# Will this change to a Trainium2 kernel pass its check?

The kernel runs 3 model parts in a row (ditxl, bertb, codegen350) on the 8 cores of one Trainium2 chip. It is written with Tile and Bass and kept as a source tree under src/, which a build step joins into one file. The check builds it, runs it in the instruction-level simulator with the race detector on, and compares the outputs with a reference. The source before the change passes.

## The change

~~~diff
--- a/src/bertb/qkv.py
+++ b/src/bertb/qkv.py
@@ -14,11 +14,12 @@
     k.dve.tensor_copy(t.b_cols[:], ps).then_inc(s.bc_dve, 1)
 def fixed(k):
     t, s, dve = k.t, k.s, k.dve
+    dve.memset(t.d_hid[64:, 4, :], 0.0).then_inc(s.bf_dve, 1)
     dve.wait_ge(s.op1_act, 6)
     for v in (t.b_qT0, t.b_qT1, t.b_kT0, t.b_kT1):
         dve.memset(v[64:128, :], 0.0).then_inc(s.bf_dve, 1)
     dve.memset(t.b_vA[:, :, :, c.E : c.E + 1], 1.0).then_inc(s.bf_dve, 1)
-    dve.wait_ge(s.bf_dve, 4)
+    dve.wait_ge(s.bf_dve, 5)
     for v in (t.b_kT0, t.b_kT1):
         dve.memset(v[c.AUG : c.AUG + 1, :], 1.0).then_inc(s.bf_dve, 1)
 def hand_over(k, p):
@@ -43,9 +44,9 @@
     into = lambda out: out.rearrange("p (i s b) -> p i s b", s=8, i=c.NT)
     ps = [k.bank(b)[:, : c.T] for b in BANKS]
     act.wait_ge(s.bc_dve, 1)
-    act.wait_ge(s.bf_dve, 7)
+    act.wait_ge(s.bf_dve, 8)
     dve.wait_ge(s.bc_dve, 1)
-    dve.wait_ge(s.bf_dve, 7)
+    dve.wait_ge(s.bf_dve, 8)
     act.wait_ge(s.bq_pe, 1)
     dve.wait_ge(s.bq_pe, 2)
     for h in range(2):
--- a/src/codegen350/ff.py
+++ b/src/codegen350/ff.py
@@ -19,19 +19,15 @@
     k.act.wait_ge(s.cf_pe, 1)
     for m in range(4):
         k.act.activation(t.c_hid[:, m, :], ps[:, m, :], ACT.Gelu_apprx_tanh, bias=t.b_cols[:, 62 + m : 63 + m]).then_inc(s.cf_act, 1)
-def share_start(k):
-    t, s, pe = k.t, k.s, k.pe
-    pe.wait_ge(s.cl_dve, 13)
-    for a in range(2):
-        o, at = k.bank(SHARE[a])[: c.B, :], slice(512 * a, 512 * a + 512)
-        pe.matmul(o, t.c_fr[:], t.c_bdn[:, at], start=True, stop=False, skip_group_check=True)
-        for i in range(4):
-            pe.matmul(o[:, 128 * i : 128 * i + 128], t.c_xm[:, (4 * a + i) % c.XC, :], t.ident[:], start=False, stop=False, skip_group_check=True)
+def own(k):
+    t = k.t
+    for arm in k.dve.switch_core_id(n=128):
+        k.dve.tensor_copy(t.c_xo[:], t.c_x[:, arm.logical % 8 % c.XC, :]).then_inc(k.s.cl_dve, 1)
 def share_down(k, a):
     o, at = k.bank(SHARE[a])[: c.B, :], slice(512 * a, 512 * a + 512)
     k.pe.wait_ge(k.s.cf_act, 4)
     for m in range(4):
-        k.pe.matmul(o, k.t.c_hid[:, m, :], k.t.c_wdn[:, m, at], start=False, stop=False, skip_group_check=True)
+        k.pe.matmul(o, k.t.c_hid[:, m, :], k.t.c_wdn[:, m, at], start=m == 0, stop=False, skip_group_check=True)
 def share(k):
     t, s, pe, act, dve = k.t, k.s, k.pe, k.act, k.dve
     pe.wait_ge(s.cs_dve, 10)
@@ -52,9 +48,12 @@
 def finish(k):
     t, s, pe, dve, pool = k.t, k.s, k.pe, k.dve, k.pool
     ps = k.bank(SUM)[: c.B, :128]
+    pe.wait_ge(s.cl_dve, 13)
+    pe.matmul(ps, t.c_xo[:], t.ident[:], start=True, stop=False)
+    pe.matmul(ps, t.ones[0:1, : c.B], t.c_bdn[:], start=False, stop=False)
     pe.wait_ge(s.x_part, exchange.RECV)
     for r in range(8):
-        last = pe.matmul(ps, t.ident[: c.B, : c.B], t.c_pr[:, r, :], start=r == 0, stop=r == 7)
+        last = pe.matmul(ps, t.ident[: c.B, : c.B], t.c_pr[:, r, :], start=False, stop=r == 7)
     last.then_inc(s.cf_pe, 1)
     dve.wait_ge(s.cf_pe, 4)
     dve.tensor_copy(t.c_blk[:], ps).then_inc(s.cf_dve, 1)
--- a/src/codegen350/plan.py
+++ b/src/codegen350/plan.py
@@ -9,7 +9,7 @@
         at,
         ("c_rot", [128, 128], BF, f, z), ("c_rot4", [128, 4, 128], BF, f, z), ("c_swap", [128, 64, 2], BF, f, z), ("c_row", [1, 2, 128], F32, f, z), ("c_cs", [1, 2, 16], BF, f, z),
         ("c_one", [1, 1], F32, f, z), ("c_csc", [128, 2], F32, f, z), ("c_hrow", [1, 2, 128], BF, f, z),
-        ("c_first", [128, 1], F32, f, z), ("c_fr", [1, B], BF, f, z), ("c_bdn", [1, D], BF, f, z),
+        ("c_bdn", [1, 128], BF, f, z),
     )
 def key(at, i, first):
     return run(at, (f"c_k{i}", CACHE, BF, first, "cattn"))
@@ -35,7 +35,7 @@
         ("c_z", [64, 2, B], BF, "cqkv", "cattn"), ("c_sb", [128, 2, B], BF, "cattn", "cattn"), ("c_nm", [B, 2], F32, "cattn", "cattn"),
         ("c_nmax", [B, 2], BF, "cattn", "cattn"), ("c_mrow", [1, 2, B], BF, "cattn", "cattn"), ("c_p", [128, 4, B], BF, f, "cattn"),
         ("c_ps", [128, 2, B], F32, "cattn", "cattn"), ("c_dd", [128, 2, B], F32, "cattn", "cattn"), ("c_u", [64, 2, B], F32, "cattn", "cattn"), ("c_mix", [128, 2, B], BF, "cattn", "cout"),
-        ("c_hid", [128, 4, B], BF, "cattn", "cout"), ("c_xm", x, BF, "cqkv", "cout"), ("c_part", [B, D], BF, "cout", "cout"),
+        ("c_hid", [128, 4, B], BF, "cattn", "cout"), ("c_xo", h, BF, "cqkv", "cout"), ("c_part", [B, D], BF, "cout", "cout"),
         ("c_pr", [B, 8, 128], BF, "cqkv", "cout"), ("c_blk", [B, 128], BF, "cout", "cout"), ("c_y", [B, 8, 128], BF, "cqkv", "cout"),
     )
 
--- a/src/codegen350/qkv.py
+++ b/src/codegen350/qkv.py
@@ -23,9 +23,6 @@
     t, m = k.t, ln(k)
     variance(k, m, 1), scaled(k, m, 1)
     affine(k, m, 1, t.c_hT[:], t.b_cols[:, 46:54], t.b_cols[:, 54:62], [j % c.XC for j in range(c.KC)])
-def own(k):
-    t = k.t
-    k.dve.tensor_scalar(t.c_xm[:], t.c_x[:], t.c_first[:], None, ALU.mult).then_inc(k.s.cl_dve, 1)
 def products(k):
     t, s, pe, dve, act = k.t, k.s, k.pe, k.dve, k.act
     for i, n in enumerate("qkv"):
--- a/src/codegen350/rot.py
+++ b/src/codegen350/rot.py
@@ -1,10 +1,4 @@
 from src.common.kernel import ALU
-def ranks(k):
-    t, s, dve = k.t, k.s, k.dve
-    for arm in dve.switch_core_id(n=128):
-        one = 1.0 if arm.logical % 8 == 0 else 0.0
-        dve.memset(t.c_first[:], one).then_inc(s.cr_dve, 1)
-        dve.memset(t.c_fr[:], one).then_inc(s.cr_dve, 1)
 def masks(k):
     t, s, dve = k.t, k.s, k.dve
     for out, value in (
@@ -15,7 +9,7 @@
 def rows(k):
     t, s, dve = k.t, k.s, k.dve
     dve.wait_ge(s.rows_c, 48)
-    dve.wait_ge(s.cr_dve, 10)
+    dve.wait_ge(s.cr_dve, 8)
     for h in range(2):
         for odd in range(2):
             at = slice(64 * h + odd, 64 * h + 32, 2)
@@ -23,7 +17,7 @@
             dve.tensor_scalar(t.c_row[:, 1, at], t.c_cs[:, 1, :], -1.0 if odd else 1.0, None, ALU.mult).then_inc(s.cr_dve, 1)
 def rotation(k, bank):
     t, s, dve, pe = k.t, k.s, k.dve, k.pe
-    pe.wait_ge(s.cr_dve, 18)
+    pe.wait_ge(s.cr_dve, 16)
     ps = k.bank(bank)[:, 0:2]
     for i in range(2):
         last = pe.matmul(ps[:, i : i + 1], t.c_row[:, i, :], t.c_one[:], start=True, stop=True)
@@ -33,16 +27,16 @@
     dve.tensor_copy(t.c_csc[:], ps).then_inc(s.cr_dve, 1)
     dve.tensor_copy(t.c_swap[:, :, 0], pairs[:, :, 1]).then_inc(s.cr_dve, 1)
     dve.tensor_copy(t.c_swap[:, :, 1], pairs[:, :, 0]).then_inc(s.cr_dve, 1)
-    dve.wait_ge(s.cr_dve, 21)
+    dve.wait_ge(s.cr_dve, 19)
     dve.tensor_scalar(t.c_swap[:], t.c_swap[:], t.c_csc[:, 1:2], None, ALU.mult).then_inc(s.cr_dve, 1)
-    dve.wait_ge(s.cr_dve, 22)
+    dve.wait_ge(s.cr_dve, 20)
     swapped = t.c_swap[:].rearrange("p a two -> p (a two)")
     dve.scalar_tensor_tensor(t.c_rot[:], t.ident[:], t.c_csc[:, 0:1], swapped, ALU.mult, ALU.add).then_inc(s.cr_dve, 1)
-    dve.wait_ge(s.cr_dve, 23)
+    dve.wait_ge(s.cr_dve, 21)
     for i in range(4):
         h, r = i // 2, i % 2
         dve.tensor_copy(t.c_rot4[:, i, 64 * r : 64 * r + 64], t.c_rot[:, 64 * h : 64 * h + 64]).then_inc(s.cr_dve, 1)
 def zeros(k):
     k.dve.memset(k.t.c_p[:], 0.0).then_inc(k.s.cr_dve, 1)
-COLUMNS, ROT = 19, 27
+COLUMNS, ROT = 17, 25
 
--- a/src/common/exchange.py
+++ b/src/common/exchange.py
@@ -2,7 +2,7 @@
 RECV = 16
 SENT = 16
 TO0 = 4
-LAST = {"sent": 3, "sent_m1": 1, "sent_mix": 2, "sent_h2": 3, "sent_h2b": 3, "sent_hand": 2, "sent_bmix": 1, "sent_hc": 1, "sent_ff": 6, "sent_x1": 1, "sent_pair": 1}
+LAST = {"sent": 2, "sent_m1": 1, "sent_m2": 1, "sent_mix": 2, "sent_h2": 3, "sent_h2b": 3, "sent_hand": 2, "sent_bmix": 1, "sent_hc": 1, "sent_ff": 6, "sent_x1": 1, "sent_pair": 1}
 def all_sent(k, engine):
     for name, n in LAST.items():
         engine.wait_ge(getattr(k.s, name), n * SENT)
--- a/src/common/sems.py
+++ b/src/common/sems.py
@@ -1,6 +1,6 @@
 from src.common.stream import NAMES as STREAM
 COMMON = (
-    "su_pool su_fix enda got0 got1 end end2 late_q late_u late_f late_v sent sent_m1 sent_mix sent_h2 sent_h2b sent_hand sent_bmix sent_hc sent_ff sent_x1 sent_pair sent0 own0 sent1 "
+    "su_pool su_fix enda got0 got1 end end2 late_q late_u late_f late_v sent sent_m1 sent_m2 sent_mix sent_h2 sent_h2b sent_hand sent_bmix sent_hc sent_ff sent_x1 sent_pair sent0 own0 sent1 "
     "own1 sent2 own2 at_pe at_max at_row at_exp at_pv at_mix"
 ).split()
 DITXL = (
--- a/src/ditxl/down.py
+++ b/src/ditxl/down.py
@@ -2,6 +2,7 @@
 from src.common.kernel import ALU
 from src.common.stream import landed
 from src.ditxl import config as c
+from src.ditxl.qkv import FIXED
 BANKS = ((0, 4, 5), (2, 3, 1))
 SUM_BANKS = ((6, 7, 6), (3, 6, 7))
 def down(k, u, first, last_chunk):
@@ -10,16 +11,18 @@
         if u == 0:
             landed(k, pe, "d_wdn")
             pe.wait_ge(s.op1_act, 6)
+            pe.wait_ge(s.bf_dve, 1)
+            pe.wait_ge(s.su_fix, FIXED)
         else:
             dve.wait_ge(s.sent_ff, 3 * exchange.SENT)
     for m in range(first, last_chunk):
         if m >= 3:
             pe.wait_ge(s.dn_dve, 9 * u + m - 2)
         ps = k.bank(BANKS[u][m % 3])[:, :384]
-        for j, n in enumerate(c.CHUNKS):
+        for j in range(5):
             if m == 0:
                 pe.wait_ge(s.up_act, 5 * u + j + 1)
-            mm = pe.matmul(ps, t.d_wdn[:n, j, 128 * m : 128 * m + 128], t.d_hid[:n, j, :], start=j == 0, stop=j == 4)
+            mm = pe.matmul(ps, t.d_wdn[:, j, 128 * m : 128 * m + 128], t.d_hid[:, j, :], start=j == 0, stop=j == 4)
         mm.then_inc(s.dn_pe, 1)
         dve.wait_ge(s.dn_pe, 9 * u + m + 1)
         dve.tensor_copy(t.d_part[:, :, m, :], ps.rearrange("p (s l) -> p s l", s=8)).then_inc(s.dn_dve, 1)
--- a/src/ditxl/heads.py
+++ b/src/ditxl/heads.py
@@ -30,5 +30,6 @@
     pe.wait_ge(s.qv_act, 2)
     attn.second_half(
         k, a, {("T0", 0): lambda: mod.second_sums(k, bank), ("T0", 1): lambda: mod.second_rest(k, bank),
-               ("T0", 3): lambda: (columns.second_biases(k), mod.second_rows(k, bank)), ("row1",): lambda: pe.wait_ge(s.md_dve, 9)})
+               ("T0", 3): lambda: (columns.second_biases(k), mod.second_rows(k, bank)), ("row1",): lambda: pe.wait_ge(s.md_dve, 9),
+               **{("T1", 2 + i): lambda i=i: mod.second_sum(k, a.o_banks[0], i) for i in range(4)}})
 
--- a/src/ditxl/mod.py
+++ b/src/ditxl/mod.py
@@ -42,13 +42,15 @@
     dve.wait_ge(s.md_pe, pe_at + 2)
     dve.tensor_copy(out[:], ps[:n, :128]).then_inc(s.md_dve, 1)
     k.pool.wait_ge(s.md_dve, dve_at + 2)
-def total(k, bank, n, every, sem, dve_at):
+def total(k, bank, n, every, sem, dve_at, senders=range(8)):
     t, s, pe = k.t, k.s, k.pe
-    pe.wait_ge(sem, exchange.RECV)
-    pe.wait_ge(s.md_dve, dve_at + 2)
-    for r in range(8):
+    if senders[0] == 0:
+        pe.wait_ge(sem, exchange.RECV)
+        pe.wait_ge(s.md_dve, dve_at + 2)
+    for r in senders:
         last = pe.matmul(k.bank(bank)[:, :n], every[:, r, :], t.ident_f[:n, :n], start=r == 0, stop=r == 7)
-    last.then_inc(s.md_pe, 1)
+    if senders[-1] == 7:
+        last.then_inc(s.md_pe, 1)
 def first(k, bank):
     t, ps = k.t, k.bank(bank)
     sums(k, ps, t.d_wm1, range(c.M1), "d_wm1")
@@ -83,11 +85,13 @@
 def second_rows(k, bank):
     t = k.t
     rows(k, k.bank(bank), c.M2, t.d_m2, t.d_m2r, 4, 7)
-    exchange.gather(k, t.d_m2a[:], t.d_m2r[:], k.s.x_m2, "R b f -> S b R f")
-def second_total(k, bank):
+    exchange.gather(k, t.d_m2a[:], t.d_m2r[:], k.s.x_m2, "R b f -> S b R f", k.s.sent_m2)
+def second_sum(k, bank, i):
+    if i == 0:
+        k.pe.wait_ge(k.s.at_mix, 2)
+    total(k, bank, c.M2, k.t.d_m2a, k.s.x_m2, 7, range(2 * i, 2 * i + 2))
+def second_values(k, bank):
     t, s, dve = k.t, k.s, k.dve
-    k.pe.wait_ge(s.at_mix, 2)
-    total(k, bank, c.M2, t.d_m2a, s.x_m2, 7)
     b = t.d_cols
     dve.wait_ge(s.md_pe, 7)
     dve.wait_ge(s.co_dve, 3)
--- a/src/ditxl/qkv.py
+++ b/src/ditxl/qkv.py
@@ -7,12 +7,12 @@
 def fixed(k):
     t, s, pool = k.t, k.s, k.pool
     todo = [(t.d_vA[:, :, :, c.E : c.E + 1], 1.0)] + [(v[64:128, :], 0.0) for v in (t.d_qT0, t.d_kT0, t.d_qT1, t.d_kT1)]
-    todo += [(v[c.AUG : c.AUG + 1, :], 1.0) for v in (t.d_kT0, t.d_kT1)]
+    todo += [(v[c.AUG : c.AUG + 1, :], 1.0) for v in (t.d_kT0, t.d_kT1)] + [(t.d_wdn[64:, 4, :], 0.0)]
     pool.wait_ge(s.su_pool, 9)
     for i, (out, value) in enumerate(todo):
         pool.wait_ge(s.su_fix, i)
         pool.memset(out, value).then_inc(s.su_fix, 1)
-FIXED = 7
+FIXED = 8
 def tokens(k):
     t, s, pe = k.t, k.s, k.pe
     pe.wait_ge(s.w_q, 16)
--- a/src/main.py
+++ b/src/main.py
@@ -17,6 +17,7 @@
         spec[layer + "_b_up"] = (ALL,)
         spec[layer + "_w_down"] = (ALL, None)
     spec["bertb_w_up"], spec["bertb_b_up"], spec["bertb_w_down"] = (None, "hbm"), ("hbm",), ("hbm", None)
+    spec["codegen350_b_down"] = (ALL,)
     spec["codegen350_w_o"] = (ALL, None)
     spec["codegen350_k_past"] = (None, ALL, None, None)
     spec["codegen350_v_past"] = (None, ALL, None, None)
--- a/src/plan.py
+++ b/src/plan.py
@@ -46,8 +46,8 @@
 LOADED = {"late_f": {"c_wdn", "c_wo"}, "late_v": {"c_v0", "c_v1", "c_v2", "c_v3"}}
 LATE = LOADED["late_f"] | LOADED["late_v"]
 NEW = {"c_nmax", "c_mrow", "c_ps", "c_dd", "c_u", "c_mix", "c_part"}
-SUM = {"c_pr", "c_blk", "c_y", "ident"}
-FIRST = {n for n, *_ in PLAN} - LATE - NEW - SUM | {"ident"}
-SECOND = NEW | LATE | {"c_sb", "c_nm", "c_p", "c_xm", "c_z", "c_v", "c_hid", "c_hrow", "c_fr", "c_bdn", "c_pr", "ones", "ident"}
+SUM = {"c_pr", "c_blk", "c_y", "c_xo", "c_bdn", "ones", "ident"}
+FIRST = {n for n, *_ in PLAN} - LATE - NEW - SUM | {"ident", "ones", "c_xo", "c_bdn"}
+SECOND = NEW | LATE | {"c_sb", "c_nm", "c_p", "c_z", "c_v", "c_hid", "c_hrow", "c_pr", "ones", "ident"}
 SECOND |= {"d_wdn", "d_hid", "d_part", "d_pr1", "d_mod", "d_r", "d_y", "d_out"}
 
--- a/src/schedule.py
+++ b/src/schedule.py
@@ -35,7 +35,7 @@
     heads.run(k)
     oproj.send_mix(k)
     own.own_rows(k, 6)
-    mod.second_total(k, 4)
+    mod.second_values(k, 4)
     own.residual(k, 6)
     oproj.turn(k, 0), oproj.project(k, 0)
     bqkv.columns(k, 7)
@@ -46,6 +46,7 @@
     oproj.project(k, 1, 1)
     k.pe.wait_ge(k.s.op0_act, 5)
     keys.turns(k, 0, (6, 7, 3))
+    warm(k, 4, 5)
     up.up(k, 0, 0, 2)
     oproj.ln2_start(k, 1)
     keys.turned(k, k.pe, 3)
@@ -57,12 +58,10 @@
     down.residual(k, 0)
     down.down(k, 0, 0, 3), down.send(k, 0, 0)
     down.down(k, 0, 3, 6), down.send(k, 0, 1)
-    down.down(k, 0, 6, 7)
+    down.down(k, 0, 6, 9)
     down.total(k, 0, 0), bqkv.hand_over(k, 0)
-    down.down(k, 0, 7, 8)
-    down.total(k, 0, 1), bqkv.hand_over(k, 1)
-    down.down(k, 0, 8, 9), down.send(k, 0, 2)
-    rot.ranks(k), rot.masks(k), rot.rows(k)
+    down.total(k, 0, 1), bqkv.hand_over(k, 1), down.send(k, 0, 2)
+    rot.masks(k), rot.rows(k)
     up.late(k, 0, 1), up.gelu(k, 1, 0, 1)
     k.act.preload_act_table_set("natural_log_exp_and_others")
     rot.rotation(k, 3)
@@ -105,7 +104,6 @@
     down.send(k, 1, 0), down.send(k, 1, 1)
     down.down(k, 1, 6, 7)
     keys.turned(k, k.pe, 8)
-    down.residual(k, 1)
 def codegen350(k):
     cqkv.ln_start(k)
     down.down(k, 1, 7, 8)
@@ -119,7 +117,7 @@
     k.pe.wait_ge(k.s.ro_act, 2)
     cqkv.products(k)
     keys.back(k, 9, 5), keys.back(k, 11, 1)
-    cqkv.own(k)
+    cff.own(k), down.residual(k, 1)
     k.act.preload_act_table(ACT.Gelu_apprx_tanh)
     k.pe.wait_ge(k.s.dn_dve, 17)
     cff.up(k, 0, 2)
@@ -133,7 +131,6 @@
     down.down(k, 1, 8, 9), down.send(k, 1, 2)
     scores.row(k)
     scores.exps(k)
-    cff.share_start(k)
     k.pe.wait_ge(k.s.dn_dve, 18)
     scores.values(k)
     cff.share_down(k, 0), cff.share_down(k, 1)
--- a/src/stream_order.py
+++ b/src/stream_order.py
@@ -7,6 +7,7 @@
     d.first(k)
     d.second(k)
     b.first(k)
+    wait(s.sent_m2, SENT)
     g.keys(k, 2), g.keys(k, 3)
     wait(s.sent_mix, 2 * SENT)
     b.up(k, 0), b.up(k, 1)
@@ -17,14 +18,13 @@
     g.keys(k, 1)
     wait(s.bo_pe, 3)
     g.qkv(k)
+    wait(s.sent_x1, SENT)
     g.values(k, 2)
-    wait(s.sent_x1, SENT)
+    wait(s.sent_pair, SENT)
     g.values(k, 1)
-    wait(s.sent_pair, SENT)
-    g.values(k, 3)
     wait(s.sent_hc, SENT)
     g.ff(k, 0)
-    g.values(k, 0)
+    g.values(k, 3), g.values(k, 0)
     g.ff(k, 1), g.out(k)
     wait(s.late_v, 64)
 
~~~

## Review

The diff moves the second modulation sum into the heads, adds warm(k, 4, 5) before up.up in src/schedule.py, and reorders down.total and the hand-over. This read of src/schedule.py asks which calls surround these hunks, and which banks they pass, from the heads to the first feed-forward part.

~~~text
$ cat -n src/schedule.py | sed -n '1,80p'
1	from concourse import mybir
2	from src.bertb import ff, qkv as bqkv
3	from src.bertb import heads as bheads
4	from src.bertb import load as bload
5	from src.bertb import oproj as boproj
6	from src.bertb import out as bout
7	from src.codegen350 import ff as cff
8	from src.codegen350 import keys, rot, scores
9	from src.codegen350 import qkv as cqkv
10	from src import stream_order as stream
11	from src.codegen350 import load as gload
12	from src.codegen350.load import COUNTS
13	from src.plan import FIRST, LOADED, SECOND, SUM
14	from src.common import exchange, setup
15	from src.common.warm import warm
16	from src.ditxl import columns, down, heads, ln1, load, mod, oproj, out, own, qkv, up
17	BF, ACT = mybir.dt.bfloat16, mybir.ActivationFunctionType
18	def first_vectors(k):
19	    mod.silu(k)
20	    load.short_rows(k)
21	    columns.first_biases(k, 6)
22	    mod.first(k, 7)
23	    load.late_rows(k), load.rows(k), bload.rows(k), gload.rows(k)
24	def start(k):
25	    k.act.preload_act_table_set("exp_and_others")
26	    setup.constants(k)
27	    load.early(k)
28	    qkv.fixed(k)
29	    mod.cond(k, 7)
30	    k.act.preload_act_table_set("natural_log_exp_and_others")
31	    ln1.ln1(k, lambda: first_vectors(k), lambda: mod.first_total(k, 7))
32	    mod.first_columns(k, 7)
33	    mod.apply_first(k)
34	def ditxl(k):
35	    heads.run(k)
36	    oproj.send_mix(k)
37	    own.own_rows(k, 6)
38	    mod.second_total(k, 4)
39	    own.residual(k, 6)
40	    oproj.turn(k, 0), oproj.project(k, 0)
41	    bqkv.columns(k, 7)
42	    oproj.turn(k, 1)
43	    oproj.ln2_start(k, 0)
44	    oproj.project(k, 1, 0, 1)
45	    oproj.ln2_end(k, 0), oproj.send_h2(k, 0)
46	    oproj.project(k, 1, 1)
47	    k.pe.wait_ge(k.s.op0_act, 5)
48	    keys.turns(k, 0, (6, 7, 3))
49	    up.up(k, 0, 0, 2)
50	    oproj.ln2_start(k, 1)
51	    keys.turned(k, k.pe, 3)
52	    up.up(k, 0, 2)
53	    oproj.ln2_end(k, 1), oproj.send_h2(k, 1)
54	    k.act.preload_act_table(ACT.Gelu_apprx_tanh)
55	    up.up(k, 1), up.up(k, 2)
56	    bqkv.fixed(k)
57	    down.residual(k, 0)
58	    down.down(k, 0, 0, 3), down.send(k, 0, 0)
59	    down.down(k, 0, 3, 6), down.send(k, 0, 1)
60	    down.down(k, 0, 6, 7)
61	    down.total(k, 0, 0), bqkv.hand_over(k, 0)
62	    down.down(k, 0, 7, 8)
63	    down.total(k, 0, 1), bqkv.hand_over(k, 1)
64	    down.down(k, 0, 8, 9), down.send(k, 0, 2)
65	    rot.ranks(k), rot.masks(k), rot.rows(k)
66	    up.late(k, 0, 1), up.gelu(k, 1, 0, 1)
67	    k.act.preload_act_table_set("natural_log_exp_and_others")
68	    rot.rotation(k, 3)
69	def bertb(k):
70	    bqkv.products(k), bqkv.empty(k)
71	    k.pe.wait_ge(k.s.cr_dve, rot.COLUMNS)
72	    late = lambda m, bank, *span: lambda: up.late(k, m, bank, *span)
73	    bheads.run(k, lambda: (down.total(k, 0, 2), boproj.residual(k)), {
74	        ("q",): late(1, 2, 0, 3), ("v",): late(1, 2, 3, 6), ("T0", 0): late(1, 2, 6), ("T0", 1): late(2, 3, 0, 2), ("T0", 2): late(2, 3, 2, 4), ("row",): late(2, 3, 4, 7), ("T1", 0): late(2, 3, 7),
75	    })
76	    boproj.send_mix(k, 8)
77	    k.pe.wait_ge(k.s.at_mix, 8)
78	    k.pe.wait_ge(k.s.up_act, 6)
79	    keys.turns(k, 3, (6, 7, 1))
80	    boproj.project(k)
~~~

The read showed oproj.project(k, 1, 1), oproj.ln2_start(k, 1) and up.up next to the place of the new warm(k, 4, 5), and mod.second_total on bank 4. From those calls, this read of src/ditxl/oproj.py asks which banks oproj writes, which engine reads them and with what waits.

~~~text
$ cat -n src/ditxl/oproj.py | sed -n '1,75p'
1	from src.common import exchange
2	from src.common.kernel import ALU, BF
3	from src.common.norm_t import Norm, affine, center, copies, mean_pe, scaled, variance
4	from src.common.stream import landed
5	from src.ditxl import config as c
6	TURN = (0, 4)
7	GROUP = ((1, 2, 3), (5, 0, 4))
8	STATS = ((6, 7), (5, 0))
9	def send_mix(k):
10	    t, s = k.t, k.s
11	    k.pool.wait_ge(s.at_mix, 4)
12	    for u, h in enumerate(c.HALVES):
13	        exchange.scatter(k, t.d_mr[:, u], t.d_mix[64 * h : 64 * h + 64], (s.x_mix0, s.x_mix1)[u], "R (S a) j f -> S (a j) R f", s.sent_mix)
14	def sems(k, u):
15	    s = k.s
16	    return ((s.op0_pe, s.op0_dve, s.op0_act), (s.op1_pe, s.op1_dve, s.op1_act))[u]
17	def turn(k, u):
18	    t, s, pe, dve = k.t, k.s, k.pe, k.dve
19	    op_pe, op_dve, _ = sems(k, u)
20	    mr = t.d_mr[:, u].rearrange("p r f -> p (r f)")
21	    ps = k.bank(TURN[u], dt=BF)[:, : c.KC * c.L].rearrange("p (f l) -> p f l", l=c.L)
22	    pe.wait_ge((s.x_mix0, s.x_mix1)[u], exchange.RECV)
23	    for f in range(c.KC):
24	        last = pe.transpose(ps[:, f, :], mr[:, 128 * f : 128 * f + 128], t.ident[: c.L, : c.L])
25	    last.then_inc(op_pe, 1)
26	    dve.wait_ge(op_pe, 1)
27	    dve.tensor_tensor(t.d_mT[:, u], ps, t.d_cols[:, c.B_V : c.B_V + 9].unsqueeze(2).to_broadcast([128, c.KC, c.L]), ALU.add).then_inc(op_dve, 1)
28	def project(k, u, first=0, last_group=3):
29	    t, pe, dve = k.t, k.pe, k.dve
30	    op_pe, op_dve, _ = sems(k, u)
31	    if first == 0:
32	        pe.wait_ge(op_dve, 1)
33	        if u == 0:
34	            landed(k, pe, "d_wo")
35	    for g in range(first, last_group):
36	        out = k.bank(GROUP[u][g])
37	        for m in range(3):
38	            f = 3 * g + m
39	            for j in range(c.KC):
40	                last = pe.matmul(out[:, c.L * m : c.L * m + c.L], t.d_wo[:, j, 128 * f : 128 * f + 128], t.d_mT[:, u, j, :], start=j == 0, stop=j == c.KC - 1)
41	        last.then_inc(op_pe, 1)
42	        dve.wait_ge(op_pe, 2 + g)
43	        for m in range(3):
44	            f = 3 * g + m
45	            last = dve.scalar_tensor_tensor(t.d_r[:, u, f, :], out[:, c.L * m : c.L * m + c.L], t.d_mod[:, 0, f : f + 1], t.d_xb[:, u, f, :], ALU.mult, ALU.add)
46	        last.then_inc(op_dve, 1)
47	def ln2(k, u):
48	    t = k.t
49	    base = {"pe": 4, "dve": 1, "act": 0}
50	    return Norm(t.d_r[:, u], t.d_rb[:, u], t.d_c[:, u], t.d_sq[:, u], t.d_rstd[:, u], t.d_t[:, u], t.eps6[:], c.D, STATS[u], sems(k, u), base)
51	def ln2_start(k, u):
52	    m = ln2(k, u)
53	    copies(k, m, 3), mean_pe(k, m, 3), center(k, m, 3)
54	def ln2_end(k, u):
55	    m, t = ln2(k, u), k.t
56	    variance(k, m, 3), scaled(k, m, 3), affine(k, m, 3, t.d_h2[:, u], t.d_mod[:, 2, :], t.d_mod[:, 1, :])
57	def send_h2(k, u):
58	    t, s = k.t, k.s
59	    for p in range(c.PIECES):
60	        k.pool.wait_ge(sems(k, u)[1], 6 + 3 * p + 3)
61	        if p and u == 0:
62	            k.pool.wait_ge(s.sent_h2, exchange.SENT * p)
63	        f = slice(3 * p, 3 * p + 3)
64	        exchange.gather(k, (t.d_h2a0, t.d_h2a1)[u][:, :, f, :], t.d_h2[:, u, f, :], getattr(s, f"x_h2_{u}{p}"), "R p k l -> S p R k l", (s.sent_h2, s.sent_h2b)[u])
~~~

The read answered the question: project(k, 1, ...) writes banks 5, 0, 4, dve reads them with op_dve counts at line 46, and STATS (line 8) gives the norm of half 1 banks 5 and 0. From the hunk's warm(k, 4, 5), this grep asks what warm does and which argument is the bank.

~~~text
$ grep -rnE 'warm|^def |matmul\(.*(bank|ps)|    for _ in' src/common/warm.py
1:def warm(k, bank, n):
3:    for _ in range(n):
4:        k.pe.matmul(k.bank(bank), k.t.ident[:], rhs, start=True, stop=True)
~~~

The grep showed that the second argument of warm is the bank, so warm(k, 4, 5) writes bank 4 five times with pe and has no wait in the matched lines. Bank 4 is also the output of group 2 of project(k, 1, 1). From the schedule, does keys.turns, which stands ahead on pe, wait for the dve read of that group?

~~~text
$ cat -n src/codegen350/keys.py | sed -n '1,60p'
1	from src.common.kernel import BF
2	from src.common.stream import landed
3	from src.codegen350 import config as c
4	GROUPS = c.B // c.GROUP
5	def tile(k, b):
6	    t = k.t
7	    return (t.c_k0, t.c_k1, t.c_k2, t.c_k3)[b // c.PIECE], b % c.PIECE
8	def key_t(k, b):
9	    v, i = tile(k, b)
10	    return v[:, i, :]
11	ORDER = (6, 7, 8, 9, 10, 11, 0, 1, 2, 3, 4, 5)
12	def up(k, r, bank):
13	    s, pe = k.s, k.pe
14	    first = c.GROUP * ORDER[r]
15	    v, i = tile(k, first)
16	    if i == 0:
17	        landed(k, pe, f"c_k{first // c.PIECE}")
18	    ps = k.bank(bank, dt=BF)
19	    for b in range(c.GROUP):
20	        last = pe.transpose(ps[:, 128 * b : 128 * b + 128], v[:, i + b, :], k.t.ident[:])
21	    last.then_inc(s.ck_pe, 1)
22	def back(k, r, bank):
23	    s, engine = k.s, (k.act, k.dve)[r % 2]
24	    v, i = tile(k, c.GROUP * ORDER[r])
25	    ps = k.bank(bank, dt=BF)
26	    engine.wait_ge(s.ck_pe, r + 1)
27	    out, src = v[:, i : i + c.GROUP, :], ps.rearrange("p (b n) -> p b n", n=128)
28	    if engine is k.act:
29	        engine.copy(out, src).then_inc(s.ck_act, 1)
30	    else:
31	        engine.tensor_copy(out, src).then_inc(s.ck_dve, 1)
32	def turns(k, first, banks):
33	    for i, bank in enumerate(banks):
34	        up(k, first + i, bank), back(k, first + i, bank)
35	def turned(k, engine, n):
36	    engine.wait_ge(k.s.ck_act, (n + 1) // 2)
37	    engine.wait_ge(k.s.ck_dve, n // 2)
~~~

The lines of keys.turns show no wait on dve: up waits for landed keys and writes banks 6, 7 and 3. What remains between project(k, 1, 1) and warm is the op0_act wait of schedule line 47. From the oproj import of norm_t, this read asks which instructions raise op0_act to 5 and which dve work they follow.

~~~text
$ cat -n src/common/norm_t.py | sed -n '1,75p'
1	from src.common.kernel import ACT, ALU
2	class Norm:
3	    def __init__(self, r, rb, c, sq, rstd, t, eps, width, banks, sems, base, sums=None):
4	        self.r, self.rb, self.c, self.sq, self.rstd, self.t, self.eps, self.width = r, rb, c, sq, rstd, t, eps, width
5	        self.banks, self.pe, self.dve, self.act, self.base = banks, *sems, base
6	        self.chunks, self.tokens = r.shape[1], r.shape[2]
7	        self.sums = list(range(self.chunks)) if sums is None else sums
8	def copies(k, m, groups):
9	    n = m.chunks // groups
10	    for g in range(groups):
11	        k.act.wait_ge(m.dve, m.base["dve"] + g + 1)
12	        k.act.copy(m.rb[:, n * g : n * g + n, :], m.r[:, n * g : n * g + n, :]).then_inc(m.act, 1)
13	def mean_pe(k, m, groups):
14	    n = m.chunks // groups
15	    ps = k.bank(m.banks[0])[:, : m.tokens]
16	    for i, j in enumerate(m.sums):
17	        if i < m.chunks and i % n == 0:
18	            k.pe.wait_ge(m.act, m.base["act"] + i // n + 1)
19	        last = k.pe.matmul(ps, k.t.ones[:], m.rb[:, j, :], start=i == 0, stop=i == len(m.sums) - 1)
20	    last.then_inc(m.pe, 1)
21	def center(k, m, groups):
22	    shape = [128, m.chunks, m.tokens]
23	    ps = k.bank(m.banks[0])[:, : m.tokens].unsqueeze(1).to_broadcast(shape)
24	    k.dve.wait_ge(m.pe, m.base["pe"] + 1)
25	    k.dve.wait_ge(m.dve, m.base["dve"] + groups)
26	    k.dve.scalar_tensor_tensor(m.c, ps, 1.0 / m.width, m.r, ALU.mult, ALU.subtract, reverse1=True).then_inc(m.dve, 1)
27	    k.act.wait_ge(m.dve, m.base["dve"] + groups + 1)
28	    k.act.activation(m.sq, m.c, ACT.Square, scale=float(m.width) ** -0.5).then_inc(m.act, 1)
29	def variance(k, m, groups):
30	    ps = k.bank(m.banks[1])[:, : m.tokens]
31	    k.pe.wait_ge(m.act, m.base["act"] + groups + 1)
32	    for i, j in enumerate(m.sums):
33	        last = k.pe.matmul(ps, k.t.ones[:], m.sq[:, j, :], start=i == 0, stop=i == len(m.sums) - 1)
34	    last.then_inc(m.pe, 1)
35	    k.act.wait_ge(m.pe, m.base["pe"] + 2)
36	    k.act.activation(m.rstd, ps, ACT.Ln, bias=m.eps).then_inc(m.act, 1)
37	    k.act.wait_ge(m.act, m.base["act"] + groups + 2)
38	    k.act.activation(m.rstd, m.rstd, ACT.Exp, scale=-0.5).then_inc(m.act, 1)
39	def scaled(k, m, groups):
40	    k.dve.wait_ge(m.act, m.base["act"] + groups + 3)
41	    k.dve.tensor_mul(m.t, m.c, m.rstd.unsqueeze(1).to_broadcast([128, m.chunks, m.tokens])).then_inc(m.dve, 1)
42	def affine(k, m, groups, out, gain, bias, of=None):
43	    k.dve.wait_ge(m.dve, m.base["dve"] + groups + 2)
44	    for j in range(out.shape[1]):
45	        i = j if of is None else of[j]
46	        k.dve.tensor_scalar(out[:, j, :], m.t[:, i, :], gain[:, j : j + 1], bias[:, j : j + 1], ALU.mult, ALU.add).then_inc(m.dve, 1)
~~~

The lines showed that Ln, in ln2_end(k, 0), raises op0_act to 5; dve runs scaled, affine and then the group 2 reads of project(k, 1, 1) later, so that wait covers none of these reads. From the earlier grep, line 2 of warm.py was unprinted: does it hold a wait, and how much of the bank is written?

~~~text
$ cat -n src/common/warm.py | sed -n '1,8p'
1	def warm(k, bank, n):
2	    rhs = k.t.ident[:].unsqueeze(1).to_broadcast([128, 4, 128])
3	    for _ in range(n):
4	        k.pe.matmul(k.bank(bank), k.t.ident[:], rhs, start=True, stop=True)
~~~

Line 2 holds no wait, and warm writes 4 by 128 columns at full bank width. The one wait left before it on pe is landed for the key tile in keys.up. From the stream_order hunk, does the load of keys 2 come after a wait that follows the op1 reads?

~~~text
$ cat -n src/stream_order.py | sed -n '1,40p'
1	from src.bertb import load as b
2	from src.codegen350 import load as g
3	from src.common.exchange import SENT
4	from src.ditxl import load as d
5	def stream(k):
6	    s, wait = k.s, k.sp.wait_ge
7	    d.first(k)
8	    d.second(k)
9	    b.first(k)
10	    g.keys(k, 2), g.keys(k, 3)
11	    wait(s.sent_mix, 2 * SENT)
12	    b.up(k, 0), b.up(k, 1)
13	    wait(s.sent_hand, 2 * SENT)
14	    b.down(k)
15	    g.keys(k, 0)
16	    wait(s.sent_bmix, SENT)
17	    g.keys(k, 1)
18	    wait(s.bo_pe, 3)
19	    g.qkv(k)
20	    g.values(k, 2)
21	    wait(s.sent_x1, SENT)
22	    g.values(k, 1)
23	    wait(s.sent_pair, SENT)
24	    g.values(k, 3)
25	    wait(s.sent_hc, SENT)
26	    g.ff(k, 0)
27	    g.values(k, 0)
28	    g.ff(k, 1), g.out(k)
29	    wait(s.late_v, 64)
~~~

Keys 2 and 3 load before the sent_mix wait, so their landing likely follows no op1 read; the loads above could still hold waits, and sent_m2 is a new gate. This grep from those names asks which waits the loads hold, who waits on op1_dve or op1_act, and where bank and landed are defined.

~~~text
$ grep -rnE 'sp\.wait_ge|wait_ge\(.*op1_|op1_(dve|act|pe)|def landed|def bank|sent_m2\b|wait\(s\.|\.bank\(4|BANKS =' src
src/ditxl/down.py:5:BANKS = ((0, 4, 5), (2, 3, 1))
src/ditxl/down.py:6:SUM_BANKS = ((6, 7, 6), (3, 6, 7))
src/ditxl/down.py:12:            pe.wait_ge(s.op1_act, 6)
src/ditxl/up.py:5:BANKS = (1, 2, 3, 6, 7)
src/ditxl/load.py:41:    k.sp.wait_ge(k.s.sent_m1, exchange.SENT)
src/ditxl/out.py:4:BANKS = ((6, 7), (1, 2))
src/ditxl/oproj.py:16:    return ((s.op0_pe, s.op0_dve, s.op0_act), (s.op1_pe, s.op1_dve, s.op1_act))[u]
src/schedule.py:179:        k.sp.wait_ge(s.x_out, exchange.RECV)
src/common/arena.py:5:BANKS = 8
src/common/stream.py:10:            k.sp.wait_ge(k.ring[i], k.counts[i])
src/common/stream.py:22:def landed(k, engine, *names):
src/common/sems.py:9:    "op0_pe op0_dve op0_act op1_pe op1_dve op1_act x_h2_00 x_h2_01 x_h2_02 x_h2_10 x_h2_11 x_h2_12 up_pe up_act dn_pe dn_dve x_ff_00 x_ff_01 "
src/common/kernel.py:17:    def bank(self, b, n=1, dt=F32):
src/stream_order.py:6:    s, wait = k.s, k.sp.wait_ge
src/stream_order.py:11:    wait(s.sent_mix, 2 * SENT)
src/stream_order.py:13:    wait(s.sent_hand, 2 * SENT)
src/stream_order.py:16:    wait(s.sent_bmix, SENT)
src/stream_order.py:18:    wait(s.bo_pe, 3)
src/stream_order.py:21:    wait(s.sent_x1, SENT)
src/stream_order.py:23:    wait(s.sent_pair, SENT)
src/stream_order.py:25:    wait(s.sent_hc, SENT)
src/stream_order.py:29:    wait(s.late_v, 64)
src/bertb/qkv.py:6:BANKS = (0, 4, 5)
src/bertb/qkv.py:17:    dve.wait_ge(s.op1_act, 6)
src/bertb/heads.py:6:O_BANKS = (6, 7)
src/codegen350/qkv.py:6:BANKS = {"q": 4, "k": 6, "v": 7, "qr": 0, "kr": 6}
~~~

The grep printed no op1_dve wait by name outside oproj.sems, and showed down.py line 12 as a pe wait on op1_act; up uses banks 1, 2, 3, 6, 7. Open are bank aliasing and landed. From the bank definition at src/common/kernel.py line 17, does bank add waits or map 4 elsewhere?

~~~text
$ cat -n src/common/kernel.py | sed -n '1,45p'
1	from types import SimpleNamespace
2	from concourse import mybir
3	from src.common.arena import BANK, place_all
4	from src.common.stream import NAMES as STREAM
5	BF, F32 = mybir.dt.bfloat16, mybir.dt.float32
6	ALU, ACT, AX = mybir.AluOpType, mybir.ActivationFunctionType, mybir.AxisListType
7	class Kernel:
8	    def __init__(self, tc, ins, outs, sems, plan, psum):
9	        nc = tc.nc
10	        self.tc, self.nc, self.ins, self.outs = tc, nc, ins, outs
11	        self.pe, self.act, self.dve, self.pool, self.sp = nc.tensor, nc.scalar, nc.vector, nc.gpsimd, nc.sync
12	        self.s = SimpleNamespace(**{n: tc.alloc_semaphore(n) for n in sems})
13	        self.t = place_all(nc, plan)
14	        self.psum = psum
15	        self.ring = [getattr(self.s, n) for n in STREAM]
16	        self.issued, self.counts, self.landed = 0, [0] * len(STREAM), {}
17	    def bank(self, b, n=1, dt=F32):
18	        v = self.psum[:, b * BANK : (b + n) * BANK]
19	        return v if dt == F32 else v.bitcast(dt)
~~~

Since bank may be plain addressing, the other half of the question is the loads: keys 2 lands through the ring in src/common/stream.py, which the grep pointed to at lines 10 and 22. Can the ring wait or landed there order pe after the dve reads of bank 4?

~~~text
$ cat -n src/common/stream.py | sed -n '1,35p'
1	RING = 8
2	NAMES = [f"stream{i}" for i in range(RING)]
3	def parts(dst, src, n):
4	    return [(dst[:, a : min(a + n, dst.shape[1])], src[:, a : min(a + n, dst.shape[1])]) for a in range(0, dst.shape[1], n)]
5	def issue(k, name, *dmas):
6	    marks = k.landed[name] = {}
7	    for dst, src in dmas:
8	        i = k.issued % RING
9	        if k.counts[i]:
10	            k.sp.wait_ge(k.ring[i], k.counts[i])
11	        k.counts[i] += 16
12	        k.issued += 1
13	        marks[k.ring[i]] = k.counts[i]
14	        k.sp.dma_start(dst, src).then_inc(k.ring[i], 16)
15	def issue_by_rank(k, name, sem, before, count, dmas_of):
16	    k.landed[name] = {sem: before + 16 * count}
17	    for arm in k.sp.switch_core_id(n=128):
18	        dmas = dmas_of(arm.logical % 8)
19	        assert len(dmas) == count
20	        for dst, src in dmas:
21	            k.sp.dma_start(dst, src).then_inc(sem, 16)
22	def landed(k, engine, *names):
23	    for n in names:
24	        for sem, count in k.landed[n].items():
25	            engine.wait_ge(sem, count)
~~~

bank is plain addressing of bank 4, and landed waits for the counts recorded for a load (lines 13 and 16), so no read line orders warm after the dve reads. Still open: the bank of second_sum and the owners of the zeroed d_hid and d_wdn rows. From those diff names, which banks are o_banks, and where are the tiles placed and written?

~~~text
$ grep -rnE 'o_banks|O_BANKS|d_hid|d_wdn|second_(sum|values|total)|Attn\(|Attention\(' src
src/ditxl/down.py:11:            landed(k, pe, "d_wdn")
src/ditxl/down.py:22:            mm = pe.matmul(ps, t.d_wdn[:n, j, 128 * m : 128 * m + 128], t.d_hid[:n, j, :], start=j == 0, stop=j == 4)
src/ditxl/plan.py:33:    return run(at, ("d_wo", [128, KC, D], BF, "load", "oproj"), ("d_wup", [128, KC, 576], BF, "load", "boproj"), ("d_wdn", [128, 5, D], BF, "load", "cqkv"))
src/ditxl/plan.py:53:        ("d_hid", [128, 5, 384], BF, "upc", "cqkv"), ("d_part", every, BF, "dnc", "cattn"), ("d_pr1", every, BF, "oproj", "cattn"),
src/ditxl/mod.py:79:def second_sums(k, bank):
src/ditxl/mod.py:87:def second_total(k, bank):
src/ditxl/up.py:24:    act.activation(t.d_hid[:n, m, :], k.bank(bank)[:n, :384], ACT.Gelu_apprx_tanh, bias=t.d_cols[:n, c.B_UP + m : c.B_UP + m + 1]).then_inc(s.up_act, 1)
src/ditxl/load.py:52:    issue(k, "d_wdn", *parts(t.d_wdn[:, :4, :], wdn, 2), (t.d_wdn[:64, 4, :], g("w_down")[512:576, :]))
src/ditxl/heads.py:11:    bank = a.o_banks[1]
src/ditxl/heads.py:32:        k, a, {("T0", 0): lambda: mod.second_sums(k, bank), ("T0", 1): lambda: mod.second_rest(k, bank),
src/schedule.py:38:    mod.second_total(k, 4)
src/common/attn.py:3:    def __init__(self, n, e, aug, scale, slots, o_banks, qT, kT, vA, pT, nmax, rec, mix, base):
src/common/attn.py:4:        self.n, self.e, self.aug, self.scale, self.slots, self.o_banks = n, e, aug, scale, slots, o_banks
src/common/attn.py:85:    o = k.bank(a.o_banks[h])
src/common/attn.py:92:    o = k.bank(a.o_banks[h])[:, : n * w].rearrange("p (j w) -> p j w", w=w)
src/plan.py:52:SECOND |= {"d_wdn", "d_hid", "d_part", "d_pr1", "d_mod", "d_r", "d_y", "d_out"}
src/bertb/heads.py:6:O_BANKS = (6, 7)
src/bertb/heads.py:9:    a = attn.Heads(c.NT, c.E, c.AUG, c.SCALE, qkv.BANKS, O_BANKS, (t.b_qT0, t.b_qT1), (t.b_kT0, t.b_kT1), t.b_vA, t.b_pT, t.b_nmax, t.b_rec, t.b_mix, BASE)
~~~

The grep showed d_wdn loaded only to row 64 in chunk 4 by load.py line 52, beside the new memset, and one d_hid lifetime, from upc to cqkv. It did not print the value of o_banks for ditxl. From its attn.py hits, does pe's at_mix wait in second_sum leave o_banks[0] free during T1, without blocking?

~~~text
$ cat -n src/common/attn.py | sed -n '68,140p'
68	        pe.wait_ge(s.at_exp, b["exp"] + n)
69	    elif i >= 3:
70	        pe.wait_ge(s.at_exp, b["exp"] + n + i - 2)
71	    r = n + 2 + 2 * i if h == 0 else 3 * n + 2 + i
72	    ps = slot(k, a, r)
73	    for x, w in spans(a):
74	        last = pe.matmul(ps[:, x : x + w], a.kT[h][:, 128 * i : 128 * i + 128], a.qT[h][:, x : x + w], start=True, stop=True)
75	    last.then_inc(s.at_pe, 1)
76	def exp(k, a, h, i):
77	    s, act, n = k.s, k.act, a.n
78	    r = n + 2 + 2 * i if h == 0 else 3 * n + 2 + i
79	    act.wait_ge(s.at_pe, a.b["pe"] + seen(a, r))
80	    act.activation(a.pT[:, h, i, :], slot(k, a, r)[:, : 128 * n], ACT.Exp, scale=a.scale).then_inc(s.at_exp, 1)
81	def pv(k, a, h, i):
82	    s, pe, n = k.s, k.pe, a.n
83	    pe.wait_ge(s.at_exp, a.b["exp"] + h * n + i + 1)
84	    w = a.e + 1
85	    o = k.bank(a.o_banks[h])
86	    for j in range(n):
87	        last = pe.matmul(o[:, w * j : w * j + w], a.pT[:, h, i, 128 * j : 128 * j + 128], a.vA[:, i, h, :w], start=i == 0 and j == 0, stop=i == n - 1, skip_group_check=True)
88	    if i == n - 1:
89	        last.then_inc(s.at_pv, 1)
90	def finish(k, a, h):
91	    s, dve, n, w = k.s, k.dve, a.n, a.e + 1
92	    o = k.bank(a.o_banks[h])[:, : n * w].rearrange("p (j w) -> p j w", w=w)
93	    dve.wait_ge(s.at_pv, a.b["pv"] + h + 1)
94	    if h == 1:
95	        dve.wait_ge(s.at_mix, a.b["mix"] + 2)
96	    dve.reciprocal(a.rec[:], o[:, :, a.e : a.e + 1]).then_inc(s.at_mix, 1)
97	    dve.wait_ge(s.at_mix, a.b["mix"] + 2 * h + 1)
98	    dve.tensor_mul(a.mix[:, :, a.e * h : a.e * h + a.e], o[:, :, : a.e], a.rec[:].to_broadcast([128, n, a.e])).then_inc(s.at_mix, 1)
99	def second_half(k, a, hooks):
100	    n = a.n
101	    at = lambda *p: p in hooks and hooks[p]()
102	    row(k, a, 0, 1)
103	    empty_row(k, a, 0, 1, k.act)
104	    for i in range(n):
105	        s_tile(k, a, 1, i)
106	        maximum(k, a, 1, i)
107	        t_tile(k, a, 0, i)
108	        exp(k, a, 0, i)
109	        at("T0", i)
110	        if i:
111	            pv(k, a, 0, i - 1)
112	    at("row1")
113	    row(k, a, 1, 0)
114	    empty_row(k, a, 1, 0, k.dve)
115	    pv(k, a, 0, n - 1)
116	    row(k, a, 1, 1)
117	    empty_row(k, a, 1, 1, k.dve)
118	    at("row")
119	    for i in range(n):
120	        t_tile(k, a, 1, i)
121	        exp(k, a, 1, i)
122	        at("T1", i)
123	        if i:
124	            pv(k, a, 1, i - 1)
125	        else:
126	            finish(k, a, 0)
127	    pv(k, a, 1, n - 1)
128	    finish(k, a, 1)
~~~

The attn.py lines answer the question: with h 0, finish is emitted at T1 step 0 and raises at_mix twice; second_sum starts at T1 step 2, so o_banks[0] was read by then and its wait closes no cycle on those lines. The heaviest hazard stays bank 4 in warm. What does the check report?

## Verdict

1. The change adds warm(k, 4, 5) after keys.turns. warm.py lines 1-4 give pe five matmuls over the whole of bank 4, with no wait.
2. In oproj.py line 7, GROUP[1][2] is bank 4. project(k, 1, 1) writes group 2 there, and dve reads it at line 45 into d_r. The reads finish with the op1_dve increment of line 46.
3. Before the change, up used banks 1, 2, 3, 6, 7 (up.py line 5). The down-projection bank 4 write comes after the pe wait op1_act 6 (down.py line 12), which follows the copies of d_r (norm_t.py lines 11-12).
4. Ahead of warm, pe has op0_act 5, raised by Ln of half 0 (norm_t.py line 36), and landed in keys.up. On dve, scaled and affine of half 0 and then the bank 4 reads come later. landed waits for load counts; keys 2 is issued ahead of the sent_mix wait. kernel.bank adds no wait. Nothing read orders the warm writes after the dve reads, so they race and can also spoil d_r.
5. second_sum waits at_mix 2 after finish of head 0 (attn.py lines 90-126), so that read is closed and does not block.
6. Still open: previous owners of d_hid's zeroed rows, the reordered values loads, c_xo and c_bdn placement, the exact renumbered counts. They weigh less than step 4.

Forecast: data race.

## The check

~~~text
tile_stack_ditxl_bertb_codegen350.py: 43 modules, 1911 lines
E   concourse.bass_interp.WorkerRaceCondition: Worker process crashed during simulation: 1 (exit code 1), 2 (exit code 1), 3 (exit code 1), 4 (exit code 1), 5 (exit code 1), 6 (exit code 1), 7 (exit code 1), 8 (exit code 1)
E   Worker 1 raised bass_rust.PsumBankConflict: PSUM bank conflict (core 0): DVE READ(banks) and the earlier PE WRITE(banks) both use PSUM bank 4, partitions 0-31, and nothing orders them: the earlier instruction is PE instruction #699 and engine DVE is only synchronized with PE instructions through #673. Two engines may not access one 2048-byte PSUM bank within the same 32-partition quadrant at the same time, reads included and whether or not their bytes overlap (here partitions 0-127 on PE and 0-127 on DVE): the bank is one single-ported RAM per partition and the hardware does not arbitrate. On trn2 the NEFF runs to completion and NRT reports TRAINIUM_NC_ERROR_TYPE_PSUM_COLLISION (NRT_EXEC_COMPLETED_WITH_ERR, code 1004), a colliding read can return corrupted data and a colliding Activation or DVE write is mostly dropped; measured for every pairing of a PE write, an Activation read or write and a DVE read or write in one block, clean across quadrants and across banks. Order the two with a semaphore wait, or put them on different banks. (neuron-cc's scheduler fences such pairs, in a 
E   Prior Instruction I-2677 :  PE Matmult out=[dt.float32@banks_set+2048:[[4096, 128], [1, 512]]] in=[dt.bfloat16@timed_kernel/ident_94_set:[[128, 128], [0, 4], [1, 128]], dt.bfloat16@timed_kernel/ident_94_set:[[128, 128], [1, 128]]] start_tensor_calc=True stop_tensor_calc=True tile_size=(128, 128) tile_position=(0, 0)  layer=timed_kernel
E   Current Instruction I-2641 : DVE TensorScalarPtr wait:S[op1_pe]>=4 out=[dt.float32@timed_kernel/d_r_182_set+720:[[864, 128], [1, 48]]] in=[dt.float32@banks_set+2048:[[4096, 128], [1, 48]], dt.float32@timed_kernel/d_mod_115_set+6:[[36, 128], [1, 1]], dt.float32@timed_kernel/d_xb_171_set+720:[[864, 128], [1, 48]]] op0=AluOpType.mult reverse0=False op1=AluOpType.add reverse1=False apply_transpose=False is_tensor_scalar_addr=False is_scalar_tensor_tensor=True is_tensor_tensor_scan=False negate_second_output=False  layer=timed_kernel
E   Prior WRITE AP: PhysicalAccessPattern(ap=[[4096, 128], [1, 512]], offset=2048, dtype=dt.float32, dynamic_ap_info=None, memref='banks', memsetref='banks_set', shape_register=None, bass_ap=None)
E   Current READ AP: PhysicalAccessPattern(ap=[[4096, 128], [1, 48]], offset=2048, dtype=dt.float32, dynamic_ap_info=None, memref='banks', memsetref='banks_set', shape_register=None, bass_ap=None)
E   Prior Instruction Traceback:
E     File "test_sim_stack_ditxl_bertb_codegen350.py", line 1161, in test_tile_stack_ditxl_bertb_codegen350
E       _rtest()
E     File "test_sim_stack_ditxl_bertb_codegen350.py", line 867, in test_tile_stack_ditxl_bertb_codegen350
E       _ret = tile_stack_ditxl_bertb_codegen350_kernel(tc, ins, outs)
E     File "src/main.py:29, in tile_stack_ditxl_bertb_codegen350_kernel
E       schedule__program(k)
E     File "src/schedule.py:157, in schedule__program
E       schedule__ditxl(k)
E     File "src/schedule.py:49, in schedule__ditxl
E       common_warm__warm(k, 4, 5)
E     File "src/common/warm.py:4, in common_warm__warm
E       k.pe.matmul(k.bank(bank), k.t.ident[:], rhs, start=True, stop=True)
E   Current Instruction Traceback:
E     File "test_sim_stack_ditxl_bertb_codegen350.py", line 1161, in test_tile_stack_ditxl_bertb_codegen350
E       _rtest()
E     File "test_sim_stack_ditxl_bertb_codegen350.py", line 867, in test_tile_stack_ditxl_bertb_codegen350
E       _ret = tile_stack_ditxl_bertb_codegen350_kernel(tc, ins, outs)
E     File "src/main.py:29, in tile_stack_ditxl_bertb_codegen350_kernel
E       schedule__program(k)
E     File "src/schedule.py:157, in schedule__program
E       schedule__ditxl(k)
E     File "src/schedule.py:46, in schedule__ditxl
E       ditxl_oproj__project(k, 1, 1)
E     File "src/ditxl/oproj.py:45, in ditxl_oproj__project
E       last = dve.scalar_tensor_tensor(t.d_r[:, u, f, :], out[:, ditxl_config__L * m : ditxl_config__L * m + ditxl_config__L], t.d_mod[:, 0, f : f + 1], t.d_xb[:, u, f, :], common_kernel__ALU.mult, common_kernel__ALU.add)
E   (The other workers' errors are in this exception's `raised`, and on stderr.)
1 failed
~~~

## Finding the cause

The message names bank 4: the dve read of project(k, 1, 1) against the pe warm write of schedule line 49, with dve synchronized by op1_pe 4 and nothing for pe. A cure is another bank or a wait. From up.up, which follows warm, which banks does it start, and after which waits?

~~~text
$ cat -n src/ditxl/up.py | sed -n '1,50p'
1	from src.common import exchange
2	from src.common.kernel import ACT
3	from src.common.stream import landed
4	from src.ditxl import config as c
5	BANKS = (1, 2, 3, 6, 7)
6	def up(k, p, first=0, last_hidden=5):
7	    t, s, pe = k.t, k.s, k.pe
8	    if p == 0 and first == 0:
9	        landed(k, pe, "d_wup")
10	    if first == 0:
11	        pe.wait_ge(getattr(s, f"x_h2_0{p}"), exchange.RECV)
12	    for m in range(first, last_hidden):
13	        n = c.CHUNKS[m]
14	        for j in range(3 * p, 3 * p + 3):
15	            last = pe.matmul(k.bank(BANKS[m])[:n, :384], t.d_wup[:, j, 128 * m : 128 * m + n], t.d_h2a0[:, :, j, :], start=j == 0, stop=j == c.KC - 1)
16	        if p == c.PIECES - 1:
17	            last.then_inc(s.up_pe, 1)
18	    if p == c.PIECES - 1:
19	        for m in range(5):
20	            gelu(k, 0, m, BANKS[m])
21	def gelu(k, u, m, bank):
22	    t, s, act, n = k.t, k.s, k.act, c.CHUNKS[m]
23	    act.wait_ge(s.up_pe, 5 * u + m + 1)
24	    act.activation(t.d_hid[:n, m, :], k.bank(bank)[:n, :384], ACT.Gelu_apprx_tanh, bias=t.d_cols[:n, c.B_UP + m : c.B_UP + m + 1]).then_inc(s.up_act, 1)
25	def late(k, m, bank, first=0, last_chunk=c.KC):
26	    t, s, pe, n = k.t, k.s, k.pe, c.CHUNKS[m]
27	    if m == 0:
28	        for p in range(c.PIECES):
29	            pe.wait_ge(getattr(s, f"x_h2_1{p}"), exchange.RECV)
30	        k.act.wait_ge(s.dn_pe, 9)
31	    for j in range(first, last_chunk):
32	        last = pe.matmul(k.bank(bank)[:n, :384], t.d_wup[:, j, 128 * m : 128 * m + n], t.d_h2a1[:, :, j, :], start=j == 0, stop=j == c.KC - 1)
33	    if last_chunk == c.KC:
34	        last.then_inc(s.up_pe, 1)
~~~

up.py answers: up starts bank 1 on pe right after warm, with waits for d_wup and x_h2_00, so bank 1 is a candidate for warm. Next, from second_values(k, 4) and a.o_banks[0] in the diff, this read of src/ditxl/heads.py asks which banks ditxl heads use.

~~~text
$ cat -n src/ditxl/heads.py | sed -n '1,40p'
1	from src.common import attn
2	from src.ditxl import config as c
3	from src.ditxl import columns, mod, qkv
4	def heads(k):
5	    t = k.t
6	    zero = dict(pe=0, max=0, row=0, exp=0, pv=0, mix=0)
7	    return attn.Heads(c.NT, c.E, c.AUG, c.SCALE, (0, 2, 6), (4, 5), (t.d_qT0, t.d_qT1), (t.d_kT0, t.d_kT1), t.d_vA, t.d_pT, t.d_nmax, t.d_rec, t.d_mix, zero)
8	def run(k):
9	    a, s, pe = heads(k), k.s, k.pe
10	    tile = lambda i: (attn.s_tile(k, a, 0, i), attn.maximum(k, a, 0, i))
11	    bank = a.o_banks[1]
12	    qkv.tokens(k)
13	    columns.columns(k, 4)
14	    qkv.turn(k, 0)
15	    qkv.empty_turn(k, k.act, 0, 0), qkv.empty_turn(k, k.dve, 1, 0)
16	    qkv.turn(k, 1)
17	    qkv.empty_turn(k, k.act, 0, 1), qkv.empty_turn(k, k.act, 1, 1)
18	    pe.wait_ge(s.qt_dve, 1)
19	    tile(0)
20	    pe.wait_ge(s.qt_act, 2)
21	    tile(1)
22	    pe.wait_ge(s.qt_act, 3)
23	    tile(2)
24	    pe.wait_ge(s.co_dve, 1)
25	    qkv.v(k, 0)
26	    tile(3), tile(4), tile(5)
27	    qkv.v(k, 1)
28	    attn.row(k, a, 0, 0)
29	    attn.empty_row(k, a, 0, 0, k.act)
30	    pe.wait_ge(s.qv_act, 2)
31	    attn.second_half(
32	        k, a, {("T0", 0): lambda: mod.second_sums(k, bank), ("T0", 1): lambda: mod.second_rest(k, bank),
33	               ("T0", 3): lambda: (columns.second_biases(k), mod.second_rows(k, bank)), ("row1",): lambda: pe.wait_ge(s.md_dve, 9),
34	               **{("T1", 2 + i): lambda i=i: mod.second_sum(k, a.o_banks[0], i) for i in range(4)}})
~~~

The ditxl o_banks are 4 and 5, so second_sum and second_values share bank 4 before project writes it. The d_hid memset ahead of the op1_act wait was left open. From the plan.py hit at line 53, behind which tiles does d_hid lie?

~~~text
$ cat -n src/ditxl/plan.py | sed -n '1,60p'
1	from concourse import mybir
2	from src.common.arena import run
3	from src.ditxl.config import D, E, KC, L, M1, M2, NT, ROWS, T
4	BF, F32 = mybir.dt.bfloat16, mybir.dt.float32
5	def columns(at):
6	    col = [128, KC]
7	    return run(
8	        at,
9	        ("d_rows", [ROWS, 128], BF, "load", "ln1"), ("d_cols", [128, ROWS], F32, "ln1", "cattn"), ("d_bm", [128, M2], F32, "ln1", "attn"),
10	        ("d_rows1", [M1, 128], BF, "load", "ln1"), ("d_b1", [128, M1], F32, "ln1", "ln1"), ("d_cond", [2, 128], BF, "load", "ln1"), ("d_cc", [128, 2], F32, "ln1", "ln1"),
11	        ("d_th", [128, 2], F32, "ln1", "ln1"), ("d_half", [128, 2], F32, "ln1", "ln1"), ("d_silu", [128, 2], BF, "ln1", "attn"),
12	        ("d_m1", [128, M1], F32, "ln1", "ln1"), ("d_m1r", [M1, 128], F32, "ln1", "ln1"),
13	        ("d_sh1", col, F32, "ln1", "qkv"), ("d_sc1", col, F32, "ln1", "qkv"),
14	        ("d_m2", [128, M2], F32, "qkv", "attn"), ("d_m2r", [M2, 128], F32, "qkv", "attn"),
15	        ("d_mod", [128, 4, KC], F32, "attn", "cattn"), ("d_mbo", col, F32, "attn", "oproj"), ("d_mbd", col, F32, "attn", "cattn"),
16	        ("d_st", [128, NT, 3, 6], F32, "ln1", "ln1"), ("d_mv", [128, NT, 2], F32, "ln1", "ln1"), ("d_rs", [128, NT], F32, "ln1", "ln1"),
17	        ("d_nmax", [128, 2 * NT], BF, "attn", "attn"), ("d_rec", [128, NT, 1], F32, "attn", "attn"),
18	    )
19	def early(at):
20	    x, at = run(at, ("d_x", [128, NT, D], BF, "load", "ln1"), ("d_xh", [128, 3, D], BF, "ln1", "ln1"))
21	    p, _ = run(x[0][3], ("d_pT", [128, 2, NT, T], BF, "attn", "attn"))
22	    qk, _ = run(x[0][3], ("d_qk", [128, NT, 288], BF, "qkv", "qkv"))
23	    xt, at = run(at, ("d_xT", [128, KC, T], BF, "ln1", "ln1"), ("d_wm1", [128, 128 * M1], BF, "load", "ln1"), ("d_wm1b", [16, 128 * M1], BF, "load", "ln1"))
24	    rest, at = run(
25	        at,
26	        ("d_hT", [128, KC, T], BF, "ln1", "qkv"), ("d_wqkv", [128, 3, KC, 144], BF, "load", "qkv"),
27	        *((f"d_{n}T{h}", [128, T], BF, "load", "attn") for n in "qk" for h in range(2)), ("d_vA", [128, NT, 2, E + 1], BF, "load", "attn"),
28	    )
29	    return x + p + qk + xt + rest, at
30	def second_mod(at):
31	    return run(at, ("d_wm2", [128, 128 * M2], BF, "load", "attn"), ("d_wm2b", [16, 128 * M2], BF, "load", "attn"))
32	def middle(at):
33	    return run(at, ("d_wo", [128, KC, D], BF, "load", "oproj"), ("d_wup", [128, KC, 576], BF, "load", "boproj"), ("d_wdn", [128, 5, D], BF, "load", "cqkv"))
34	def rows(at):
35	    ch, f = [128, 2, KC, L], "oproj"
36	    first, mid = run(
37	        at,
38	        ("d_mix", [128, NT, 144], BF, "attn", "attn"), ("d_mr", [L, 2, 8, 144], BF, "load", f), ("d_xo", [2 * L, D], BF, "load", f),
39	        ("d_xb", ch, F32, "attn", f), ("d_mT", ch, BF, f, f), ("d_rb", ch, BF, f, f), ("d_c", ch, BF, f, f),
40	        ("d_sq", ch, BF, f, f), ("d_rstd", [128, 2, L], F32, f, f), ("d_t", ch, BF, f, f),
41	    )
42	    blocks, _ = run(mid, ("d_m1a", [M1, 8, 128], F32, "load", "ln1"), ("d_m2a", [M2, 8, 128], F32, "load", "attn"))
43	    last, end = run(
44	        mid,
45	        ("d_h2", ch, BF, f, "upn"), ("d_out", [L, 2, D], BF, "upn", "cattn"), ("d_r", ch, F32, f, "cattn"), ("d_y", ch, BF, "dnc", "cattn"),
46	    )
47	    return first + blocks + last, end
48	def ff(at):
49	    every = [128, 8, KC, L]
50	    return run(
51	        at,
52	        ("d_h2a0", every, BF, "oproj", "upn"), ("d_pr0", every, BF, "oproj", "upn"), ("d_h2a1", every, BF, "oproj", "boproj"),
53	        ("d_hid", [128, 5, 384], BF, "upc", "cqkv"), ("d_part", every, BF, "dnc", "cattn"), ("d_pr1", every, BF, "oproj", "cattn"),
54	    )
~~~

The plan lines show d_hid behind d_h2a0, d_pr0 and d_h2a1, but not which earlier tile lies under its range, so that stays open. The message concerns bank 4 alone. This patch moves warm to bank 1: does the check pass once its writes no longer meet the op1 reads?

The message names PSUM bank 4: the pe Matmult of warm, src/schedule.py line 49, against the dve read in project(k, 1, 1), oproj.py line 45. dve waits for op1_pe 4, but pe never waits for the op1_dve count of that read before warm. The pe waits between, op0_act 5 and landed keys, do not follow it. The line warm(k, 4, 5) of the change set it off. In bank 1, GROUP[0][0], the dve reads of half 0 raise op0_dve, copies wait for that on act, and Ln raises op0_act to 5 later; pe waits for 5 ahead of keys.turns. Bank 1 is also the one where up.up starts on pe directly after warm with start=True.

~~~diff
--- a/src/schedule.py
+++ b/src/schedule.py
@@ -46,7 +46,7 @@
     oproj.project(k, 1, 1)
     k.pe.wait_ge(k.s.op0_act, 5)
     keys.turns(k, 0, (6, 7, 3))
-    warm(k, 4, 5)
+    warm(k, 1, 5)
     up.up(k, 0, 0, 2)
     oproj.ln2_start(k, 1)
     keys.turned(k, k.pe, 3)
~~~

The bank 4 conflict should go away, since warm writes bank 1 after its half 0 readers and before up.up restarts it on the same engine. The whole check likely passes; the earlier owners of d_hid's memory and the renumbered counts remain less certain.

~~~text
tile_stack_ditxl_bertb_codegen350.py: 43 modules, 1911 lines
Relative error of output 0 in the simulator: 2.491e-03
Relative error of output 1 in the simulator: 5.730e-03
Relative error of output 2 in the simulator: 7.262e-03
1 passed
~~~

## Why

The change inserted warm(k, 4, 5) at src/schedule.py line 49, and warm has pe write PSUM bank 4 without a wait of its own. In src/ditxl/oproj.py, project(k, 1, 1) fills that bank with group 2, and dve reads it at line 45. The wait for op0_act 5 on pe stands ahead of warm, but Ln of half 0 raises that count before dve reaches these reads. The run reported PsumBankConflict on bank 4, naming both instructions. With the bank argument alone changed to 1, the check passed, which bears out the bank choice as the cause. In these runs, warm behind op0_act 5 held on bank 1, whose reads of half 0 by dve precede that count, and failed on bank 4, whose reads of half 1 follow it.

Read before the verdict: src/schedule.py:1-80, src/ditxl/oproj.py:1-75, src/codegen350/keys.py:1-60, src/common/norm_t.py:1-75, src/common/warm.py:1-8, src/stream_order.py:1-40, src/common/kernel.py:1-45, src/common/stream.py:1-35, src/common/attn.py:68-140.
